# Will this change to a Trainium2 kernel pass its check?

The kernel runs 3 model parts in a row (f5, fnetb, gmlpl) on the 8 cores of one Trainium2 chip. It is written with Tile and Bass and kept as a source tree under src/, which a build step joins into one file. The check builds it, runs it in the instruction-level simulator with the race detector on, and compares the outputs with a reference. The source before the change passes.

## The change

~~~diff
--- a/src/common/exchange.py
+++ b/src/common/exchange.py
@@ -1,3 +1,4 @@
+from src.common.order import until
 ALL = [list(range(8))]
 class Exchange:
     def __init__(self, tc):
@@ -5,15 +6,18 @@
     def ready(self, *outs, sends=1):
         self.block = self.tc.collective(replica_groups=ALL, shared_outs=list(outs), sems=sends)
         self.cc, self.sent = self.block.__enter__(), 0
-    def _send(self, parts, how, sizes):
-        got = self.cc.sems[self.sent]
-        inc = sum(self.cc.remote_dma_broadcast_einops(out, mine, remote_sem=got, sizes=sizes, **{how: p}) for out, mine, p in parts)
+    def _send(self, parts, how, sizes, behind=None):
+        got, inc = self.cc.sems[self.sent], 0
+        for out, mine, pattern in parts:
+            inc += self.cc.remote_dma_broadcast_einops(out, mine, remote_sem=got, sizes=sizes, **{how: pattern})
+            if behind is not None:
+                until(self, self.cc.last_trigger.ins, behind)
         self.cc.wait_inc(got, inc, acquire=[out for out, _, _ in parts])
         self.sent += 1
         if self.sent == len(self.cc.sems):
             self.block.__exit__(None, None, None)
-    def gather(self, parts, **sizes):
-        self._send(parts, "repeat", sizes)
+    def gather(self, parts, behind=None, **sizes):
+        self._send(parts, "repeat", sizes, behind)
     def scatter(self, parts, **sizes):
         self._send(parts, "rearrange", sizes)
 
--- a/src/common/norm.py
+++ b/src/common/norm.py
@@ -4,7 +4,7 @@
     nc = k.nc
     for i, piece in enumerate(pieces):
         nc.vector.bn_stats(out=raw[:, i, :], in_=piece)
-    nc.vector.bn_aggr(out=mv, in_=raw[:, : len(pieces), :])
+    return nc.vector.bn_aggr(out=mv, in_=raw[:, : len(pieces), :])
 def rstd(k, out, var, eps, then=None):
     k.tables.activate(out, var, ACT.Sqrt, bias=eps)
     if then is not None:
--- a/src/common/weights.py
+++ b/src/common/weights.py
@@ -18,6 +18,7 @@
             slot = f"{self.name}{s}"
             mine = range(2 * s, min(2 * s + 2, self.tiles))
             k.stream.load(slot, [(k[slot][:, :, t % 2, :], src[t]) for t in mine], queue)
-    def view(self, k, t, block):
-        return k[f"{self.name}{t // 2}"][:, block, t % 2, :]
+    def view(self, k, t, block, count=1):
+        tile = k[f"{self.name}{t // 2}"]
+        return tile[:, block, t % 2, :] if count == 1 else tile[:, block : block + count, t % 2, :]
 
--- a/src/f5/attend.py
+++ b/src/f5/attend.py
@@ -1,6 +1,7 @@
 from src.common.arena import BankRing
 from src.common.ctx import ACT, ALU, AX
 from src.f5.config import HALF, SCALE, TILES
+from src.f5.qkv import values
 UNITS = [(h, th) for h in range(2) for th in range(2)]
 def maxima(k, unit, m, ring):
     (h, th), nc = unit, k.nc
@@ -52,10 +53,14 @@
     def ahead(i):
         if i < len(tiles):
             maxima(k, *tiles[i], small)
-    accs, steps = {}, [(u, r) for u in range(4) for r in range(3)]
+    accs, steps, rest = {}, [(u, r) for u in range(4) for r in range(3)], BankRing(k.arena, (2, 3))
     for i in range(3):
         ahead(i)
+        if i < 2:
+            values(k, 2 + i, rest)
     row(k, UNITS[0], small)
+    values(k, 4, rest)
+    values(k, 5, rest)
     ahead(3)
     for i, (u, r) in enumerate(steps):
         scores(k, UNITS[u], 2 * r, wide)
--- a/src/f5/config.py
+++ b/src/f5/config.py
@@ -7,9 +7,9 @@
 SCALE = 0.125
 HALF = T // 2
 W_MOD = Matrix("f5.wmod", KD, 2, 384)
-W_O = Matrix("f5.wo", KD, 2, 512)
-W_UP = Matrix("f5.wup", KD, 4, 512)
-W_DOWN = Matrix("f5.wdown", KH, 2, 512)
+W_O = Matrix("f5.wo", KD, 4, 256)
+W_UP = Matrix("f5.wup", KD, 8, 256)
+W_DOWN = Matrix("f5.wdown", KH, 4, 256)
 SHIFT1, SCALE1, GATE1, SHIFT2, SCALE2, GATE2 = range(6)
 SHARDS = {
     "f5_w_mod": (None, ("core_a", "core_b", "hbm")),
--- a/src/f5/ffn.py
+++ b/src/f5/ffn.py
@@ -26,7 +26,7 @@
             nc.vector.tensor_scalar(out=out, in0=src, scalar1=scale, scalar2=shift, op0=ALU.mult, op1=ALU.add)
 def up(k, m):
     ps = k.arena.bank(m % 6)[:, 0, :OWN]
-    pairs = [(W_UP.view(k, t, m // 4)[:, 128 * (m % 4) : 128 * (m % 4) + 128], k["f5.h2T"][:, t, :]) for t in range(KD)]
+    pairs = [(W_UP.view(k, t, m // 2)[:, 128 * (m % 2) : 128 * (m % 2) + 128], k["f5.h2T"][:, t, :]) for t in range(KD)]
     accumulate(k, ps, pairs)
     k.tables.activate(k["f5.hidT"][:, m, :], ps, ACT.Gelu_apprx_tanh, bias=k["f5.bup"][:, m : m + 1])
 def down(k, ps, tiles):
@@ -35,7 +35,7 @@
             lhs, rhs = bias.pair(k, "f5.down", OWN, 512 * n, 512)
             k.nc.tensor.matmul(ps[n], lhsT=lhs, rhs=rhs, start=True, stop=False)
         for t in tiles:
-            k.nc.tensor.matmul(ps[n], lhsT=k["f5.hidT"][:, t, :], rhs=W_DOWN.view(k, t, n), start=False, stop=t == KH - 1)
+            k.nc.tensor.matmul(ps[n], lhsT=k["f5.hidT"][:, t, :], rhs=W_DOWN.view(k, t, 2 * n, 2), start=False, stop=t == KH - 1)
 def run(k):
     norm(k)
     ps = [k.arena.bank(6 + n)[:OWN, 0, :] for n in range(2)]
--- a/src/f5/front.py
+++ b/src/f5/front.py
@@ -7,48 +7,48 @@
     consts.rest(k)
     blank(k)
     ps = k.arena.bank(0, 2)
-    mod.matvec(k, ps)
-    mod.send(k, ps)
-    for q in range(6):
-        angles.spread(k, q)
-    k.exchange.ready(k["f5.all"][:])
     norm1.stats(k, 0)
     norm1.stats(k, 1)
     norm1.scales(k, 0)
     norm1.shift(k, 1)
     norm1.shift(k, 0)
+    mod.matvec(k, ps, range(0, 4))
     norm1.stats(k, 2)
     norm1.flip(k, 1)
     norm1.flip(k, 0)
-    angles.flip(k, 0)
     norm1.stats(k, 3)
     norm1.scales(k, 2)
     norm1.shift(k, 3)
     norm1.shift(k, 2)
-    angles.flip(k, 1)
+    mod.matvec(k, ps, range(4, 8))
+    mod.send(k, ps)
+    for q in range(6):
+        angles.spread(k, q)
+    k.exchange.ready(k["f5.all"][:])
     columns(k, k["f5.cols"], k["f5.rows"], mod.ROWS, 2)
     norm1.stats(k, 4)
     norm1.flip(k, 3)
     warm(k, 0.4, 1)
     norm1.flip(k, 2)
-    angles.flip(k, 2)
-    mod.take(k)
     norm1.stats(k, 5)
     norm1.scales(k, 4)
     norm1.shift(k, 5)
     norm1.shift(k, 4)
-    angles.flip(k, 3)
+    for q in range(3):
+        angles.flip(k, q)
     warm(k, 0.8, 1)
     norm1.flip(k, 5)
     warm(k, 0.4, 1)
     norm1.flip(k, 4)
-    angles.flip(k, 4)
-    angles.flip(k, 5)
+    for q in range(3, 6):
+        angles.flip(k, q)
+    warm(k, 0.6, 1)
+    mod.take(k)
 def blank(k):
     nc = k.nc
     for h in range(2):
         for name, row in (("q", 0.0), ("k", -1.0)):
-            nc.vector.memset(k[f"f5.{name}{h}"][64:128, :], 0.0)
-            nc.vector.memset(k[f"f5.{name}{h}"][64:65, :], row)
-        nc.vector.memset(k["f5.v"][:, :, h, 64 - 64 * h : 128 - 64 * h], 1.0)
+            nc.gpsimd.memset(k[f"f5.{name}{h}"][64:128, :], 0.0)
+            nc.gpsimd.memset(k[f"f5.{name}{h}"][64:65, :], row)
+        nc.gpsimd.memset(k["f5.v"][:, :, h, 64 - 64 * h : 128 - 64 * h], 1.0)
 
--- a/src/f5/hand.py
+++ b/src/f5/hand.py
@@ -1,6 +1,6 @@
-def gather(k):
+def gather(k, behind):
     y, pattern = k["f5.y"], "R (j i) c -> S (R i) j c"
-    k.exchange.gather([(k["f5.side"][:], y[0:64, 768:1024], pattern), (k["f5.low"][:], y[64:96, :], pattern)], i=16)
+    k.exchange.gather([(k["f5.side"][:], y[0:64, 768:1024], pattern), (k["f5.low"][:], y[64:96, :], pattern)], behind, i=16)
 def store(k):
     out = k.outs[0].rearrange("(j p) c -> p j c", p=128)
     k.nc.sync.dma_start(out=out[:, 2:6, 0:768], in_=k["fb.x0"][:])
--- a/src/f5/load.py
+++ b/src/f5/load.py
@@ -4,11 +4,11 @@
 def first(k):
     ins, sync, scalar = k.ins, k.nc.sync, k.nc.scalar
     load_rows(k, k["f5.cond"], [(0, ins["f5_cond"][0, :])], sync)
-    for s in range(W_MOD.count):
-        W_MOD.load(k, ins["f5_w_mod"], [s], (sync, scalar)[s % 2])
     x = ins["f5_x"].rearrange("(q p) d -> q p d", p=128)
     for q in range(TILES):
-        k.stream.load(f"f5.x{q}", [(k[f"f5.x{q}"][:], x[q])], (sync, scalar)[q % 2])
+        k.stream.load(f"f5.x{q}", [(k[f"f5.x{q}"][:], x[q])], scalar)
+        if q < W_MOD.count:
+            W_MOD.load(k, ins["f5_w_mod"], [q])
     for i, name in enumerate(("cos", "sin")):
         sync.dma_start(out=k["f5.cs"][:, i, :, :], in_=ins[f"f5_{name}"].rearrange("(q p) e -> p q e", p=128))
     parts = [ins[f"f5_w_{name}"].rearrange("(k p) n -> p k n", p=128) for name in "qkv"]
--- a/src/f5/mod.py
+++ b/src/f5/mod.py
@@ -8,8 +8,8 @@
     k.tables.activate(out[:, 0, :], cols[:], ACT.Tanh, scale=0.5)
     nc.vector.tensor_scalar(out=out[:, 1, :], in0=out[:, 0, :], scalar1=0.5, scalar2=0.5, op0=ALU.mult, op1=ALU.add)
     nc.vector.tensor_tensor(out=k["f5.silub"][:], in0=out[:, 1, :], in1=cols[:], op=ALU.mult)
-def matvec(k, ps):
-    for t in range(KD):
+def matvec(k, ps, tiles):
+    for t in tiles:
         for half in range(2):
             k.nc.tensor.matmul(
                 ps[0:1, half, :384], lhsT=k["f5.silub"][:, t : t + 1], rhs=W_MOD.view(k, t, half), start=t == 0, stop=t == KD - 1
--- a/src/f5/proj.py
+++ b/src/f5/proj.py
@@ -21,10 +21,11 @@
     for n in range(2):
         cut = slice(512 * n, 512 * n + 512)
         ps = k.arena.bank(4 + n)[:OWN, 0, :]
-        pairs = [(k["f5.all"][:, t, :], W_O.view(k, t, n)) for t in range(KD)]
-        done = accumulate(k, ps, [bias.pair(k, "f5.o", OWN, 512 * n, 512)] + pairs)
+        pairs = [(k["f5.all"][:, t, :], W_O.view(k, t, 2 * n, 2)) for t in range(KD)]
+        first = accumulate(k, ps, [bias.pair(k, "f5.o", OWN, 512 * n, 512)] + pairs[:1], stop=False)
         if n == 0:
-            k.stream.hold(done)
+            k.stream.hold(first)
+        accumulate(k, ps, pairs[1:], start=False)
         gated(k, ps, 0, cut, k["f5.own"], k["f5.xa"])
         k.nc.vector.bn_stats(out=k["f5.stat2"][:, 6 * n : 6 * n + 6], in_=k["f5.xa"][:, cut])
 
--- a/src/f5/qkv.py
+++ b/src/f5/qkv.py
@@ -1,7 +1,7 @@
 from src.common.ctx import ACT, ALU
 from src.common.pe import accumulate
 from src.common.rows import columns
-from src.f5.config import HALF, KD, KH, TILES
+from src.f5.config import HALF, KD, KH
 def fold(k):
     nc, w = k.nc, k["f5.wqkv"]
     for t in range(KD):
@@ -50,8 +50,7 @@
     project(k, 1, 1, ring)
     rotate(k, 1, 0, ring)
     values(k, 0, ring)
+    values(k, 1, ring)
     rotate(k, 1, 1, ring)
-    for m in range(1, TILES):
-        values(k, m, ring)
     columns(k, k["f5.bup"], k["f5.urows"], KH, 7)
 
--- a/src/fnetb/config.py
+++ b/src/fnetb/config.py
@@ -3,10 +3,10 @@
 OWN, HALF = 64, 384
 KD, KH = D // 128, H // 128
 HH = H // 2
-W_COS = Matrix("fb.cosd", KD, 2, HALF)
-W_SIN = Matrix("fb.sind", KD, 2, HALF)
-W_UP = [Matrix(f"fb.wup{n}.", KD, 6, 512) for n in range(2)]
-W_DOWN = [Matrix(f"fb.wdown{n}.", KH, 2, HALF) for n in range(2)]
+W_COS = Matrix("fb.cosd", KD, 4, 192)
+W_SIN = Matrix("fb.sind", KD, 4, 192)
+W_UP = [Matrix(f"fb.wup{n}.", KD, 12, 256) for n in range(2)]
+W_DOWN = [Matrix(f"fb.wdown{n}.", KH, 4, 192) for n in range(2)]
 NORMS = ("a0", "b0", "a1", "b1")
 SHARDS = {}
 
--- a/src/fnetb/ffn.py
+++ b/src/fnetb/ffn.py
@@ -16,7 +16,7 @@
                 lhs, rhs = bias.pair(k, f"fb.up{n}", 64, HH * h + 512 * b, 512)
             else:
                 side, c = divmod(i - 1, 3)
-                lhs, rhs = k["fb.x1T"][:, c, 64 * side : 64 * side + 64], W_UP[n].view(k, i - 1, 3 * h + b)
+                lhs, rhs = k["fb.x1T"][:, c, 64 * side : 64 * side + 64], W_UP[n].view(k, i - 1, 6 * h + 2 * b, 2)
             k.nc.tensor.matmul(ps[64 * h : 64 * h + 64, :], lhsT=lhs, rhs=rhs, start=i == 0, stop=i == KD)
     k.tables.activate(k["fb.hid"][:, b, :], ps, ACT.Gelu_apprx_tanh)
 def flip(k, b):
@@ -29,7 +29,7 @@
         side, i = divmod(t, KH // 2)
         for h in range(2):
             k.nc.tensor.matmul(
-                ps[64 * h : 64 * h + 64, :], lhsT=k["fb.hidT"][:, i, 64 * side : 64 * side + 64], rhs=W_DOWN[n].view(k, t, h),
+                ps[64 * h : 64 * h + 64, :], lhsT=k["fb.hidT"][:, i, 64 * side : 64 * side + 64], rhs=W_DOWN[n].view(k, t, 2 * h, 2),
                 start=t == 0, stop=t == KH - 1,
             )
 def run(k, n):
--- a/src/fnetb/hand.py
+++ b/src/fnetb/hand.py
@@ -6,17 +6,18 @@
         k.exchange.gather([(k["fb.x0"][:, :, cut], y[0:64, cut], BY_TOKEN)], i=16)
     for h in range(2):
         k.nc.vector.tensor_copy(out=k["fb.own"][64 * h : 64 * h + 64, :], in_=y[0:64, 384 * h : 384 * h + 384])
-def rows(k, out, first, last):
+def rows(k, out, first, last, behind=None):
     x2 = k["fb.x2"]
-    k.exchange.gather([(out[:, :, 384 * h : 384 * h + 384], x2[64 * h + first : 64 * h + last, :], BY_TOKEN) for h in range(2)], i=16)
+    parts = [(out[:, :, 384 * h : 384 * h + 384], x2[64 * h + first : 64 * h + last, :], BY_TOKEN) for h in range(2)]
+    k.exchange.gather(parts, behind, i=16)
 def again(k):
     for h in range(2):
         out = k["fb.x1"][:, :, 384 * h : 384 * h + 384]
         k.exchange.gather([(out, k["fb.x2"][64 * h : 64 * h + 64, :], BY_TOKEN)], i=16)
 def leave(k):
     rows(k, k["g.x"], 32, 64)
-def gather(k):
-    rows(k, k["fb.out"], 0, 32)
+def gather(k, behind):
+    rows(k, k["fb.out"], 0, 32, behind)
 def store(k):
     out = k.outs[1].rearrange("(j p) c -> p j c", p=128)
     k.nc.sync.dma_start(out=out[:, 2:4, :], in_=k["g.x"][:])
--- a/src/fnetb/mix.py
+++ b/src/fnetb/mix.py
@@ -21,7 +21,7 @@
     for s, w in enumerate((W_COS, W_SIN)):
         for h in range(2):
             k.nc.tensor.matmul(
-                ps[64 * h : 64 * h + 64, :], lhsT=k["fb.ab"][:, c, 64 * s : 64 * s + 64], rhs=w.view(k, c, h),
+                ps[64 * h : 64 * h + 64, :], lhsT=k["fb.ab"][:, c, 64 * s : 64 * s + 64], rhs=w.view(k, c, 2 * h, 2),
                 start=c + s == 0, stop=c == KD - 1 and s == 1,
             )
 def run(k, n):
@@ -30,5 +30,5 @@
     ps = k.arena.bank(4)[:, 0, :HALF]
     for c in range(KD):
         channels(k, ps, c)
-    k.nc.vector.tensor_tensor(out=k["fb.z"][:], in0=ps, in1=k["fb.own"][:], op=ALU.add)
+    return k.nc.vector.tensor_tensor(out=k["fb.z"][:], in0=ps, in1=k["fb.own"][:], op=ALU.add)
 
--- a/src/gmlpl/config.py
+++ b/src/gmlpl/config.py
@@ -3,9 +3,9 @@
 CH = H // 8
 KD = D // 128
 KC = CH // 128
-W_U = Matrix("g.wu", KD, 1, CH)
-W_V = Matrix("g.wv", KD, 1, CH)
-W_OUT = Matrix("g.wout", KC, 2, 512)
+W_U = Matrix("g.wu", KD, 3, 128)
+W_V = Matrix("g.wv", KD, 3, 128)
+W_OUT = Matrix("g.wout", KC, 4, 256)
 SHARDS = {
     "gmlpl_g_s0": (("core_a", "core_b", "hbm"),),
     "gmlpl_b_s0": (("core_a", "core_b", "hbm"),),
--- a/src/gmlpl/inner.py
+++ b/src/gmlpl/inner.py
@@ -10,8 +10,8 @@
 def norm(k):
     nc, x, st, xn = k.nc, k["g.x"], k["g.stat"], k["g.xn"]
     for j in range(2):
-        pieces = [x[:, j, 256 * c : 256 * c + 256] for c in (0, 1, 2, 0)]
-        moments(k, st[:, j, 24:26], st[:, j, 0:24].rearrange("p (c s) -> p c s", s=6), pieces)
+        pieces = [x[:, j, 0:512], x[:, j, 512:768], x[:, j, 0:256]]
+        first = moments(k, st[:, j, 24:26], st[:, j, 0:18].rearrange("p (c s) -> p c s", s=6), pieces)
     rstd(k, st[:, :, 26:27], st[:, :, 25:26], k["c.eps"][:, 1:2], ACT.Gelu_apprx_tanh)
     offset(k, st[:, :, 27:28], st[:, :, 24:25], st[:, :, 26:27])
     center_act(k, xn[:, 1, :], x[:, 1, :], st[:, 1, 26:27], st[:, 1, 27:28])
@@ -27,11 +27,12 @@
             nc.scalar.activation(out=k["g.hT"][:, t, :], in_=src, func=ACT.Identity, scale=gain, bias=shift)
         else:
             nc.vector.tensor_scalar(out=k["g.hT"][:, t, :], in0=src, scalar1=gain, scalar2=shift, op0=ALU.mult, op1=ALU.add)
+    return first
 def gate_half(k):
     nc, v = k.nc, k["g.v"]
     for j in range(2):
         ps = k.arena.bank(3 + j)[:, 0, :CH]
-        pairs = [(k["g.hT"][:, t, 128 * j : 128 * j + 128], W_V.view(k, t, 0)) for t in range(KD)]
+        pairs = [(k["g.hT"][:, t, 128 * j : 128 * j + 128], W_V.view(k, t, 0, 3)) for t in range(KD)]
         accumulate(k, ps, [bias.pair(k, "g.v", 128, 0, CH)] + pairs)
         k.tables.activate(v[:, j, :], ps, ACT.Gelu_apprx_tanh)
         nc.vector.bn_stats(out=k["g.bn"][:, j, :], in_=v[:, j, :])
@@ -39,7 +40,7 @@
 def other_half(k):
     for m in range(KC):
         ps = k.arena.bank(5 + m)[:, 0, :256]
-        accumulate(k, ps, [(W_U.view(k, t, 0)[:, 128 * m : 128 * m + 128], k["g.hT"][:, t, :]) for t in range(KD)])
+        accumulate(k, ps, [(W_U.view(k, t, m), k["g.hT"][:, t, :]) for t in range(KD)])
         k.tables.activate(k["g.uT"][:, m, :], ps, ACT.Gelu_apprx_tanh, bias=column(k, "b_in0", m))
     k.tables.swap(ACT.Sqrt)
 
--- a/src/gmlpl/outer.py
+++ b/src/gmlpl/outer.py
@@ -24,7 +24,7 @@
         for n in range(2):
             ps = k.arena.bank(3 + 2 * j + n)[:, 0, :]
             cut = slice(512 * n, 512 * n + 512)
-            accumulate(k, ps, [(k["g.gated"][:, m, 128 * j : 128 * j + 128], W_OUT.view(k, m, n)) for m in range(KC)])
+            accumulate(k, ps, [(k["g.gated"][:, m, 128 * j : 128 * j + 128], W_OUT.view(k, m, 2 * n, 2)) for m in range(KC)])
             if n:
                 nc.vector.tensor_copy(out=part[:, j, cut], in_=ps)
             else:
--- a/src/schedule.py
+++ b/src/schedule.py
@@ -53,15 +53,15 @@
     position.mask(k)
     ffn.run(k)
     fb_hand.enter(k)
-    hand.gather(k)
-    k.exchange.ready(k["fb.x1"][:], sends=2)
     fb_mix.prepare(k)
     fb_load.spread(k, 6)
     warm(k, 2.5, 5)
 def fnetb(k):
     for n in range(2):
-        fb_mix.run(k, n)
+        mixed = fb_mix.run(k, n)
         if n == 0:
+            hand.gather(k, mixed)
+            k.exchange.ready(k["fb.x1"][:], sends=2)
             fb_load.down(k, 0, 1)
             fb_load.up(k, 1)
         else:
@@ -80,11 +80,11 @@
         else:
             fb_norm.run(k, "b1", k["fb.x2"][:])
             fb_hand.leave(k)
-            fb_hand.gather(k)
-            k.exchange.ready(k["g.bns"][:])
             warm(k, 2.5, 5)
 def gmlpl(k):
-    inner.norm(k)
+    first = inner.norm(k)
+    fb_hand.gather(k, first)
+    k.exchange.ready(k["g.bns"][:])
     hand.store(k)
     inner.gate_half(k)
     k.exchange.ready(k["g.parts"][:])
~~~

## Review

The diff makes exchange.py import until from src.common.order and moves values() of tiles 2 to 5 into attend.py with BankRing(k.arena, (2, 3)). The first question is where until, BankRing and values are defined and used in src.

~~~text
$ grep -rnE 'until\(|BankRing|values\(|last_trigger|\.hold\(|common\.order|def bank|def accumulate|exchange\.ready|warm\(' src
src/schedule.py:3:from src.common.arena import Arena, BankRing
src/schedule.py:33:    k.exchange.ready(k["f5.modrows"][:])
src/schedule.py:42:    qkv.run(k, BankRing(k.arena, range(7)))
src/schedule.py:46:    k.exchange.ready(k["fb.x0"][:], k["f5.side"][:], k["f5.low"][:], sends=3)
src/schedule.py:48:    warm(k, 0.6, 2)
src/schedule.py:57:    k.exchange.ready(k["fb.x1"][:], sends=2)
src/schedule.py:60:    warm(k, 2.5, 5)
src/schedule.py:77:            k.exchange.ready(k["g.x"][:], k["fb.out"][:], sends=2)
src/schedule.py:79:            warm(k, 2.0, 5)
src/schedule.py:84:            k.exchange.ready(k["g.bns"][:])
src/schedule.py:85:            warm(k, 2.5, 5)
src/schedule.py:90:    k.exchange.ready(k["g.parts"][:])
src/schedule.py:95:    k.exchange.ready(k["g.out"][:])
src/common/arena.py:62:    def bank(self, first, count=1, dtype=F32):
src/common/arena.py:66:class BankRing:
src/common/stream.py:1:from src.common.order import until
src/common/stream.py:13:                until(self.k, self.k.tc.active_crit_inst, self.gate)
src/common/order.py:3:def until(k, later, earlier):
src/common/pe.py:2:def accumulate(k, out, pairs, start=True, stop=True):
src/common/pe.py:10:def warm(k, us, bank):
src/fnetb/mix.py:15:        k.stream.hold(done)
src/fnetb/norm.py:10:    warm(k, 1.5, 7)
src/build.py:68:        self.imports = list(dict.fromkeys([m for m, _, _ in self.names.values()] + list(self.modules.values())))
src/build.py:170:    for m in LOADED.values():
src/f5/proj.py:27:            k.stream.hold(done)
src/f5/front.py:14:    k.exchange.ready(k["f5.all"][:])
src/f5/front.py:32:    warm(k, 0.4, 1)
src/f5/front.py:41:    warm(k, 0.8, 1)
src/f5/front.py:43:    warm(k, 0.4, 1)
src/f5/mod.py:23:    k.stream.hold(nc.vector.tensor_tensor(out=mod[:], in0=ps[:, 0, :48], in1=k["f5.cols"][:, 0:48], op=ALU.add))
src/f5/ffn.py:16:    warm(k, 1.0, 0)
src/f5/attend.py:1:from src.common.arena import BankRing
src/f5/attend.py:50:    small, wide = BankRing(k.arena, (0, 1)), BankRing(k.arena, (4, 6), 2)
src/f5/qkv.py:31:def values(k, m, ring):
src/f5/qkv.py:52:    values(k, 0, ring)
src/f5/qkv.py:55:        values(k, m, ring)
~~~

The grep put BankRing at src/common/arena.py:66, until at src/common/order.py:3 and values at src/f5/qkv.py:31; attend.py:50 already has BankRing(k.arena, (0, 1)) and BankRing(k.arena, (4, 6), 2). Hazards so far: banks 2 and 3 shared with accs, bytes, until's order, the late exchange.ready. How does arena.py place memory, and what do bank and BankRing return?

~~~text
$ cat -n src/common/arena.py | sed -n '1,80p'
1	import random
2	from dataclasses import dataclass
3	from concourse import mybir
4	F32, BF16 = mybir.dt.float32, mybir.dt.bfloat16
5	SBUF_BYTES = 206 * 1024
6	BANK_BYTES = 2048
7	WIDTH = {F32: 4, BF16: 2}
8	@dataclass(frozen=True)
9	class Slot:
10	    name: str
11	    shape: tuple
12	    dtype: object
13	    first: str
14	    last: str
15	    @property
16	    def nbytes(self):
17	        size = WIDTH[self.dtype]
18	        for n in self.shape[1:]:
19	            size *= n
20	        return -(-size // 32) * 32
21	def pack(slots, index):
22	    at, done = {}, []
23	    for s in slots:
24	        lo, hi = index[s.first], index[s.last]
25	        spot = 0
26	        for a, b in sorted((a, b) for a, b, i, j in done if i <= hi and lo <= j):
27	            if spot + s.nbytes <= a:
28	                break
29	            spot = max(spot, b)
30	        if spot + s.nbytes > SBUF_BYTES:
31	            return None
32	        at[s.name] = spot
33	        done.append((spot, spot + s.nbytes, lo, hi))
34	    return at
35	def place(slots, order):
36	    index = {stage: i for i, stage in enumerate(order)}
37	    for i, stage in enumerate(order):
38	        live = sum(s.nbytes for s in slots if index[s.first] <= i <= index[s.last])
39	        assert live <= SBUF_BYTES, f"{stage} needs {live} bytes of {SBUF_BYTES}"
40	    for seed in range(400):
41	        noise = random.Random(seed)
42	        span = {s.name: (index[s.last] - index[s.first] + 1) * (1 + (noise.random() if seed else 0)) for s in slots}
43	        at = pack(sorted(slots, key=lambda s: (-span[s.name], -s.nbytes)), index)
44	        if at:
45	            return at
46	    raise AssertionError("no packing found: shorten the life of some slots")
47	class Arena:
48	    def __init__(self, sbuf, psum, slots, order):
49	        self.sbuf, self.psum = sbuf, psum
50	        self.slots = {s.name: s for s in slots}
51	        assert len(self.slots) == len(slots), "two slots have the same name"
52	        self.at = place(slots, order)
53	        self.live = {}
54	    def __getitem__(self, name):
55	        if name not in self.live:
56	            self.live[name] = self.fresh(name)
57	        return self.live[name]
58	    def fresh(self, name):
59	        s, flat = self.slots[name], name.replace(".", "_")
60	        self.live[name] = self.sbuf.tile(list(s.shape), s.dtype, name=flat, tag=flat, offset=self.at[name])
61	        return self.live[name]
62	    def bank(self, first, count=1, dtype=F32):
63	        name = f"bank{first}_{count}_{'f' if dtype == F32 else 'h'}"
64	        shape = [128, count, BANK_BYTES // WIDTH[dtype]]
65	        return self.psum.tile(shape, dtype, name=name, tag=name, offset=first * BANK_BYTES)
66	class BankRing:
67	    def __init__(self, arena, firsts, count=1):
68	        self.arena, self.firsts, self.count, self.turn = arena, list(firsts), count, 0
69	    def next(self, dtype=F32):
70	        first = self.firsts[self.turn % len(self.firsts)]
71	        self.turn += 1
72	        return self.arena.bank(first, self.count, dtype)
~~~

arena.py packs each slot by its first and last stage (lines 21 to 46), so a slot's bytes may go to another tensor after its last stage; values now also runs from attend.py. From the qkv.py hunk: which slots does values read and write?

~~~text
$ cat -n src/f5/qkv.py | sed -n '1,60p'
1	from src.common.ctx import ACT, ALU
2	from src.common.pe import accumulate
3	from src.common.rows import columns
4	from src.f5.config import HALF, KD, KH, TILES
5	def fold(k):
6	    nc, w = k.nc, k["f5.wqkv"]
7	    for t in range(KD):
8	        if t % 3 == 2:
9	            nc.scalar.activation(out=k["f5.wf"][:, :, t, :], in_=w[:, :, t, :], func=ACT.Copy, scale=k["f5.scale"][:, 0, t : t + 1])
10	        else:
11	            nc.vector.tensor_scalar_mul(k["f5.wf"][:, :, t, :], w[:, :, t, :], k["f5.scale"][:, 0, t : t + 1])
12	    ps = k.arena.bank(7)
13	    for i in range(3):
14	        accumulate(k, ps[:, 0, i : i + 1], [(w[:, i, t, :], k["f5.shiftb"][:, t : t + 1]) for t in range(KD)])
15	    nc.vector.tensor_tensor(out=k["f5.bqkv"][:], in0=ps[:, 0, 0:3], in1=k["f5.cols"][:, 48:51], op=ALU.add)
16	def project(k, i, j, ring):
17	    cut, raw = slice(HALF * j, HALF * j + HALF), k["f5.raw"]
18	    ps = ring.next()
19	    accumulate(k, ps[:, 0, :HALF], [(k["f5.wf"][:, i, t, :], k["f5.hT"][:, t, cut]) for t in range(KD)])
20	    k.nc.scalar.activation(out=raw[:, i, cut], in_=ps[:, 0, :HALF], func=ACT.Identity, bias=k["f5.bqkv"][:, i : i + 1])
21	    k.nc.vector.tensor_tensor(out=k["f5.rot"][:, j, 0, :], in0=raw[:, i, cut], in1=k["f5.cosT"][:, 0, cut], op=ALU.mult)
22	def rotate(k, i, j, ring):
23	    cut, nc = slice(HALF * j, HALF * j + HALF), k.nc
24	    ps = ring.next()
25	    nc.tensor.matmul(ps[:, 0, :HALF], lhsT=k["c.turn"][:], rhs=k["f5.raw"][:, i, cut], start=True, stop=True)
26	    a, b = k["f5.rot"][:, j, 0, :], k["f5.rot"][:, j, 1, :]
27	    nc.vector.tensor_tensor(out=b, in0=ps[:, 0, :HALF], in1=k["f5.cosT"][:, 1, cut], op=ALU.mult)
28	    for h in range(2):
29	        lanes = slice(64 * h, 64 * h + 64)
30	        nc.vector.tensor_tensor(out=k[f"f5.{'qk'[i]}{h}"][0:64, cut], in0=a[lanes], in1=b[lanes], op=ALU.add)
31	def values(k, m, ring):
32	    nc, bv = k.nc, k["f5.bv"]
33	    if m == 0:
34	        ps = ring.next()
35	        spread = k["f5.bqkv"][:, 2:3].broadcast_to([128, 128])
36	        nc.tensor.matmul(ps[:, 0, :128], lhsT=spread, rhs=k["c.idf"][:], start=True, stop=True)
37	        nc.scalar.copy(out=bv[:], in_=ps[:, 0, :128])
38	    ps = ring.next()
39	    accumulate(k, ps[:, 0, :128], [(k["f5.hT"][:, t, 128 * m : 128 * m + 128], k["f5.wf"][:, 2, t, :]) for t in range(KD)])
40	    for h in range(2):
41	        cut = slice(64 * h, 64 * h + 64)
42	        nc.vector.tensor_tensor(out=k["f5.v"][:, m, h, cut], in0=ps[:, 0, cut], in1=bv[:, cut], op=ALU.add)
43	def run(k, ring):
44	    fold(k)
45	    project(k, 0, 0, ring)
46	    project(k, 0, 1, ring)
47	    rotate(k, 0, 0, ring)
48	    project(k, 1, 0, ring)
49	    rotate(k, 0, 1, ring)
50	    project(k, 1, 1, ring)
51	    rotate(k, 1, 0, ring)
52	    values(k, 0, ring)
53	    rotate(k, 1, 1, ring)
54	    for m in range(1, TILES):
55	        values(k, m, ring)
56	    columns(k, k["f5.bup"], k["f5.urows"], KH, 7)
~~~

values reads f5.hT, f5.wf and f5.bv and writes f5.v (lines 31 to 42); run now leaves tiles 2 to 5 to attend.py. Up to which stage do f5.hT, f5.wf and f5.bv keep their bytes, and which slot lines begin at a stage called attend?

~~~text
$ grep -rnE '"f5\.(hT|wf|bv|v|raw|rot|bqkv|wqkv|xn)"|attend' src
src/schedule.py:8:from src.f5 import attend, ffn, front, hand, load, plan, proj, qkv
src/schedule.py:18:ORDER = ["start", "f5.front", "f5.qkv", "f5.attend", "f5.proj", "f5.up", "f5.down", "f5.hand"]
src/schedule.py:45:    attend.run(k)
src/fnetb/plan.py:6:    Slot("fb.ct", (128, 512), BF16, "f5.attend", "f5.hand"),
src/fnetb/plan.py:8:    Slot("fb.vec", (2, 10, HALF), BF16, "f5.attend", "f5.hand"),
src/fnetb/plan.py:14:    *[Slot(f"fb.x{n}", (128, 4, 768), BF16, first, last) for n, first, last in ((0, "f5.attend", "g.in"), (1, "f5.hand", "fb.mix1"))],
src/f5/norm1.py:17:    st, xn, x = k["f5.stat"][:, q, :], k["f5.xn"][:, q % 3, :], k[f"f5.x{q}"][:]
src/f5/norm1.py:25:        transpose(k, ps[:, t, :], k["f5.xn"][:, q % 3, 128 * t : 128 * t + 128])
src/f5/norm1.py:26:    out, src = columns_of(k["f5.hT"][:], q), ps.rearrange("p k (s i) -> p k s i", s=8)
src/f5/front.py:53:        nc.vector.memset(k["f5.v"][:, :, h, 64 - 64 * h : 128 - 64 * h], 1.0)
src/f5/plan.py:12:    Slot("f5.wqkv", (128, 3, KD, 128), BF16, "start", "f5.qkv"),
src/f5/plan.py:28:    Slot("f5.xn", (128, 3, 1024), BF16, "f5.front", "f5.front"),
src/f5/plan.py:29:    Slot("f5.hT", (128, KD, T), BF16, "f5.front", "f5.qkv"),
src/f5/plan.py:32:    Slot("f5.wf", (128, 3, KD, 128), BF16, "f5.qkv", "f5.qkv"),
src/f5/plan.py:33:    Slot("f5.bqkv", (128, 3), F32, "f5.qkv", "f5.qkv"),
src/f5/plan.py:34:    Slot("f5.bv", (128, 128), F32, "f5.qkv", "f5.qkv"),
src/f5/plan.py:35:    Slot("f5.raw", (128, 2, T), BF16, "f5.qkv", "f5.qkv"),
src/f5/plan.py:36:    Slot("f5.rot", (128, 2, 2, HALF), BF16, "f5.qkv", "f5.qkv"),
src/f5/plan.py:37:    Slot("f5.q0", (128, T), BF16, "start", "f5.attend"),
src/f5/plan.py:38:    Slot("f5.q1", (128, T), BF16, "start", "f5.attend"),
src/f5/plan.py:39:    Slot("f5.k0", (128, T), BF16, "start", "f5.attend"),
src/f5/plan.py:40:    Slot("f5.k1", (128, T), BF16, "start", "f5.attend"),
src/f5/plan.py:41:    Slot("f5.v", (128, TILES, 2, 128), BF16, "start", "f5.attend"),
src/f5/plan.py:42:    Slot("f5.max", (128, 4, 3, 2), F32, "f5.attend", "f5.attend"),
src/f5/plan.py:43:    Slot("f5.maxb", (128, 4, 3), BF16, "f5.attend", "f5.attend"),
src/f5/plan.py:44:    Slot("f5.p0", (128, TILES, HALF), BF16, "f5.attend", "f5.attend"),
src/f5/plan.py:45:    Slot("f5.p1", (128, TILES, HALF), BF16, "f5.attend", "f5.attend"),
src/f5/plan.py:46:    Slot("f5.sum", (128, T), F32, "f5.attend", "f5.attend"),
src/f5/plan.py:47:    Slot("f5.mix", (128, T), BF16, "f5.attend", "f5.proj"),
src/f5/plan.py:56:    Slot("f5.side", (128, 4, 256), BF16, "f5.attend", "g.in"),
src/f5/plan.py:57:    Slot("f5.low", (128, 2, 1024), BF16, "f5.attend", "g.in"),
src/f5/attend.py:33:            acc, lhsT=k["f5.v"][:, r + j, h, :], rhs=k[f"f5.p{th}"][:, r + j, :], start=r + j == 0, stop=r + j == TILES - 1
src/f5/load.py:15:    k.stream.load("f5.wqkv", [(k["f5.wqkv"][:, i, :, :], part) for i, part in enumerate(parts)])
src/f5/qkv.py:6:    nc, w = k.nc, k["f5.wqkv"]
src/f5/qkv.py:9:            nc.scalar.activation(out=k["f5.wf"][:, :, t, :], in_=w[:, :, t, :], func=ACT.Copy, scale=k["f5.scale"][:, 0, t : t + 1])
src/f5/qkv.py:11:            nc.vector.tensor_scalar_mul(k["f5.wf"][:, :, t, :], w[:, :, t, :], k["f5.scale"][:, 0, t : t + 1])
src/f5/qkv.py:15:    nc.vector.tensor_tensor(out=k["f5.bqkv"][:], in0=ps[:, 0, 0:3], in1=k["f5.cols"][:, 48:51], op=ALU.add)
src/f5/qkv.py:17:    cut, raw = slice(HALF * j, HALF * j + HALF), k["f5.raw"]
src/f5/qkv.py:19:    accumulate(k, ps[:, 0, :HALF], [(k["f5.wf"][:, i, t, :], k["f5.hT"][:, t, cut]) for t in range(KD)])
src/f5/qkv.py:20:    k.nc.scalar.activation(out=raw[:, i, cut], in_=ps[:, 0, :HALF], func=ACT.Identity, bias=k["f5.bqkv"][:, i : i + 1])
(47 lines in all)
~~~

src/f5/plan.py lines 29, 32 and 34 end f5.hT, f5.wf and f5.bv at f5.qkv and the diff leaves plan.py alone, so values 2 to 5 use them one stage late. From the attend.py hunk: which slots first used in f5.attend are written before values 5, and do accs share banks 2 and 3?

~~~text
$ cat -n src/f5/attend.py | sed -n '1,80p'
1	from src.common.arena import BankRing
2	from src.common.ctx import ACT, ALU, AX
3	from src.f5.config import HALF, SCALE, TILES
4	UNITS = [(h, th) for h in range(2) for th in range(2)]
5	def maxima(k, unit, m, ring):
6	    (h, th), nc = unit, k.nc
7	    cut = slice(HALF * th + 128 * m, HALF * th + 128 * m + 128)
8	    for j in range(2):
9	        ps = ring.next()[:, 0, :HALF]
10	        nc.tensor.matmul(ps, lhsT=k[f"f5.q{h}"][:, cut], rhs=k[f"f5.k{h}"][:, HALF * j : HALF * j + HALF], start=True, stop=True)
11	        nc.vector.tensor_reduce(out=k["f5.max"][:, 2 * h + th, m, j : j + 1], in_=ps, axis=AX.X, op=ALU.max)
12	def row(k, unit, ring):
13	    (h, th), nc = unit, k.nc
14	    at = 2 * h + th
15	    nc.vector.tensor_reduce(out=k["f5.maxb"][:, at, :], in_=k["f5.max"][:, at, :, :], axis=AX.X, op=ALU.max)
16	    ps = ring.next()
17	    for m in range(3):
18	        nc.tensor.matmul(
19	            ps[64:65, 0, 128 * m : 128 * m + 128], lhsT=k["f5.maxb"][:, at, m : m + 1], rhs=k["c.idb"][:], start=True, stop=True
20	        )
21	    nc.scalar.copy(out=k[f"f5.q{h}"][64:65, HALF * th : HALF * th + HALF], in_=ps[64:65, 0, :HALF])
22	def scores(k, unit, r, ring):
23	    (h, th), nc = unit, k.nc
24	    ps = ring.next()
25	    for j in range(2):
26	        keys = k[f"f5.k{h}"][:, 128 * (r + j) : 128 * (r + j) + 128]
27	        nc.tensor.matmul(ps[:, j, :HALF], lhsT=keys, rhs=k[f"f5.q{h}"][:, HALF * th : HALF * th + HALF], start=True, stop=True)
28	    k.tables.activate(k[f"f5.p{th}"][:, r : r + 2, :], ps[:, :, :HALF], ACT.Exp, scale=SCALE)
29	def mix(k, unit, r, acc):
30	    h, th = unit
31	    for j in range(2):
32	        k.nc.tensor.matmul(
33	            acc, lhsT=k["f5.v"][:, r + j, h, :], rhs=k[f"f5.p{th}"][:, r + j, :], start=r + j == 0, stop=r + j == TILES - 1
34	        )
35	def halves(unit, acc):
36	    return (acc[64 * x : 64 * x + 64, :] for x in ((0, 1) if unit[0] == 0 else (1, 0)))
37	def place(unit):
38	    h, th = unit
39	    return slice(64 * h, 64 * h + 64), slice(HALF * th, HALF * th + HALF)
40	def invert(k, unit, acc, step):
41	    rec = k["f5.sum"][place(unit)]
42	    if step == 0:
43	        k.tables.activate(rec, [*halves(unit, acc)][1], ACT.Ln)
44	    else:
45	        k.tables.activate(rec, rec, ACT.Exp, scale=-1.0)
46	def normalize(k, unit, acc):
47	    at = place(unit)
48	    k.nc.vector.tensor_tensor(out=k["f5.mix"][at], in0=[*halves(unit, acc)][0], in1=k["f5.sum"][at], op=ALU.mult)
49	def run(k):
50	    small, wide = BankRing(k.arena, (0, 1)), BankRing(k.arena, (4, 6), 2)
51	    tiles = [(unit, m) for unit in UNITS for m in range(3)]
52	    def ahead(i):
53	        if i < len(tiles):
54	            maxima(k, *tiles[i], small)
55	    accs, steps = {}, [(u, r) for u in range(4) for r in range(3)]
56	    for i in range(3):
57	        ahead(i)
58	    row(k, UNITS[0], small)
59	    ahead(3)
60	    for i, (u, r) in enumerate(steps):
61	        scores(k, UNITS[u], 2 * r, wide)
62	        if r == 0:
63	            accs[u] = k.arena.bank(2 + u % 2)[:, 0, :HALF]
64	        ahead(4 + i)
65	        if i:
66	            v, s = steps[i - 1]
67	            mix(k, UNITS[v], 2 * s, accs[v])
68	        if r < 2 and u > 0:
69	            invert(k, UNITS[u - 1], accs[u - 1], r)
70	        if r == 1 and u < 3:
71	            row(k, UNITS[u + 1], small)
72	        if r == 2 and u > 0:
73	            normalize(k, UNITS[u - 1], accs[u - 1])
74	    mix(k, UNITS[3], 4, accs[3])
75	    invert(k, UNITS[3], accs[3], 0)
76	    invert(k, UNITS[3], accs[3], 1)
77	    k.tables.swap(ACT.Sqrt)
78	    normalize(k, UNITS[3], accs[3])
79	    k.exchange.scatter([(k["f5.all"][:], k["f5.mix"][:], "R p (S t) -> S p R t")])
~~~

attend.py writes f5.max in maxima (line 11) and f5.maxb in row (line 15) before the moved values 4 and 5, while f5.p0 and f5.p1 come later in scores; accs take banks 2 and 3 only from line 63. From the schedule.py hunk: what is loaded between qkv.run and the end of attend.run, and with what slot list is Arena built?

~~~text
$ cat -n src/schedule.py | sed -n '14,88p'
14	from src.fnetb import plan as fb_plan
15	from src.gmlpl import inner, outer, position
16	from src.gmlpl import load as g_load
17	from src.gmlpl import plan as g_plan
18	ORDER = ["start", "f5.front", "f5.qkv", "f5.attend", "f5.proj", "f5.up", "f5.down", "f5.hand"]
19	ORDER += [f"fb.{stage}{n}" for n in range(2) for stage in ("mix", "up", "down")] + ["g.in", "g.out", "end"]
20	SLOTS = consts.SLOTS + bias.SLOTS + plan.SLOTS + fb_plan.SLOTS + g_plan.SLOTS
21	ENGINES = {getattr(mybir.EngineType, name) for name in ("PE", "Activation", "DVE", "Pool", "SP")}
22	def run(k):
23	    with k.tc.sbuf_pool(name="arena", bufs=1) as sbuf, k.tc.psum_pool(name="banks", bufs=1) as psum:
24	        k.arena = Arena(sbuf, psum, SLOTS, ORDER)
25	        k.exchange, k.stream, k.tables = Exchange(k.tc), Stream(k), Tables(k)
26	        with k.tc.manual_schedule(engines=ENGINES):
27	            f5(k)
28	            fnetb(k)
29	            gmlpl(k)
30	def f5(k):
31	    consts.identity(k)
32	    load.first(k)
33	    k.exchange.ready(k["f5.modrows"][:])
34	    bias.clear(k)
35	    front.run(k)
36	    load.second(k)
37	    load.biases(k)
38	    fb_load.biases(k)
39	    g_load.biases(k)
40	    load.small(k)
41	    fb_load.fourier(k)
42	    qkv.run(k, BankRing(k.arena, range(7)))
43	    fb_load.rows(k)
44	    fb_load.vectors(k)
45	    attend.run(k)
46	    k.exchange.ready(k["fb.x0"][:], k["f5.side"][:], k["f5.low"][:], sends=3)
47	    proj.gate(k, 0, 0)
48	    warm(k, 0.6, 2)
49	    proj.run(k)
50	    fb_load.up(k, 0)
51	    fb_load.down(k, 0, 0)
52	    g_load.small(k)
53	    position.mask(k)
54	    ffn.run(k)
55	    fb_hand.enter(k)
56	    hand.gather(k)
57	    k.exchange.ready(k["fb.x1"][:], sends=2)
58	    fb_mix.prepare(k)
59	    fb_load.spread(k, 6)
60	    warm(k, 2.5, 5)
61	def fnetb(k):
62	    for n in range(2):
63	        fb_mix.run(k, n)
64	        if n == 0:
65	            fb_load.down(k, 0, 1)
66	            fb_load.up(k, 1)
67	        else:
68	            fb_load.down(k, 1, 0)
69	            fb_load.down(k, 1, 1)
70	            g_load.weights(k)
71	        fb_norm.run(k, f"a{n}", k["fb.xa"][:], k["fb.res"][:], k["fb.bb"][:, n, :])
72	        fb_ffn.enter(k)
73	        fb_ffn.run(k, n)
74	        if n == 0:
75	            fb_norm.run(k, "b0", k["fb.x2"][:], k["fb.own"][:], k["fb.b_b0"][:])
76	            fb_hand.again(k)
77	            k.exchange.ready(k["g.x"][:], k["fb.out"][:], sends=2)
78	            position.prepare(k)
79	            warm(k, 2.0, 5)
80	        else:
81	            fb_norm.run(k, "b1", k["fb.x2"][:])
82	            fb_hand.leave(k)
83	            fb_hand.gather(k)
84	            k.exchange.ready(k["g.bns"][:])
85	            warm(k, 2.5, 5)
86	def gmlpl(k):
87	    inner.norm(k)
88	    hand.store(k)
~~~

schedule.py runs fb_load.rows and fb_load.vectors (lines 43, 44) before attend.run, under manual_schedule, with SLOTS of five lists (line 20). Whether f5.max, f5.maxb or such a load lands on f5.hT, f5.wf or f5.bv decides the matter. What shapes and lives does f5/plan.py give all its slots?

~~~text
$ cat -n src/f5/plan.py | sed -n '1,80p'
1	from src.common.arena import BF16, F32, Slot
2	from src.f5.config import HALF, KD, KH, OWN, T, TILES, W_DOWN, W_MOD, W_O, W_UP
3	SLOTS = [
4	    Slot("f5.cond", (KD, 128), BF16, "start", "f5.front"),
5	    Slot("f5.urows", (KH, 128), BF16, "f5.front", "f5.qkv"),
6	    Slot("f5.bup", (128, KH), F32, "f5.qkv", "f5.down"),
7	    Slot("f5.ccols", (128, KD), F32, "start", "f5.front"),
8	    Slot("f5.rows", (64, 128), BF16, "start", "f5.front"),
9	    Slot("f5.cols", (128, 64), F32, "f5.front", "f5.qkv"),
10	    *W_MOD.slots("start", "f5.front"),
11	    *[Slot(f"f5.x{q}", (128, 1024), BF16, "start", "f5.front") for q in range(TILES)],
12	    Slot("f5.wqkv", (128, 3, KD, 128), BF16, "start", "f5.qkv"),
13	    Slot("f5.cs", (128, 2, TILES, 32), BF16, "start", "f5.front"),
14	    Slot("f5.own", (OWN, 1024), BF16, "f5.front", "f5.proj"),
15	    *W_O.slots("f5.qkv", "f5.proj"),
16	    *W_UP.slots("f5.qkv", "f5.up"),
17	    *W_DOWN.slots("f5.qkv", "f5.down"),
18	    Slot("f5.silu", (128, 3, KD), F32, "f5.front", "f5.front"),
19	    Slot("f5.silub", (128, KD), BF16, "f5.front", "f5.front"),
20	    Slot("f5.modrow", (1, 768), F32, "f5.front", "f5.front"),
21	    Slot("f5.modrows", (48, 128), F32, "start", "f5.front"),
22	    Slot("f5.mod", (128, 48), F32, "f5.front", "f5.down"),
23	    Slot("f5.scale", (128, 2, KD), F32, "f5.front", "f5.up"),
24	    Slot("f5.shiftb", (128, KD), BF16, "f5.front", "f5.qkv"),
25	    Slot("f5.gate", (OWN, 2, 1024), F32, "f5.proj", "f5.down"),
26	    Slot("f5.two", (128, 2, KD), BF16, "f5.proj", "f5.up"),
27	    Slot("f5.stat", (128, TILES, 24), F32, "f5.front", "f5.front"),
28	    Slot("f5.xn", (128, 3, 1024), BF16, "f5.front", "f5.front"),
29	    Slot("f5.hT", (128, KD, T), BF16, "f5.front", "f5.qkv"),
30	    Slot("f5.spread", (128, TILES, 2, 128), BF16, "f5.front", "f5.front"),
31	    Slot("f5.cosT", (128, 2, T), BF16, "f5.front", "f5.qkv"),
32	    Slot("f5.wf", (128, 3, KD, 128), BF16, "f5.qkv", "f5.qkv"),
33	    Slot("f5.bqkv", (128, 3), F32, "f5.qkv", "f5.qkv"),
34	    Slot("f5.bv", (128, 128), F32, "f5.qkv", "f5.qkv"),
35	    Slot("f5.raw", (128, 2, T), BF16, "f5.qkv", "f5.qkv"),
36	    Slot("f5.rot", (128, 2, 2, HALF), BF16, "f5.qkv", "f5.qkv"),
37	    Slot("f5.q0", (128, T), BF16, "start", "f5.attend"),
38	    Slot("f5.q1", (128, T), BF16, "start", "f5.attend"),
39	    Slot("f5.k0", (128, T), BF16, "start", "f5.attend"),
40	    Slot("f5.k1", (128, T), BF16, "start", "f5.attend"),
41	    Slot("f5.v", (128, TILES, 2, 128), BF16, "start", "f5.attend"),
42	    Slot("f5.max", (128, 4, 3, 2), F32, "f5.attend", "f5.attend"),
43	    Slot("f5.maxb", (128, 4, 3), BF16, "f5.attend", "f5.attend"),
44	    Slot("f5.p0", (128, TILES, HALF), BF16, "f5.attend", "f5.attend"),
45	    Slot("f5.p1", (128, TILES, HALF), BF16, "f5.attend", "f5.attend"),
46	    Slot("f5.sum", (128, T), F32, "f5.attend", "f5.attend"),
47	    Slot("f5.mix", (128, T), BF16, "f5.attend", "f5.proj"),
48	    Slot("f5.all", (128, 8, OWN), BF16, "f5.front", "f5.proj"),
49	    Slot("f5.t", (OWN, 1024), F32, "f5.proj", "f5.down"),
50	    Slot("f5.xa", (OWN, 1024), F32, "f5.proj", "f5.down"),
51	    Slot("f5.stat2", (OWN, 24), F32, "f5.proj", "f5.up"),
52	    Slot("f5.xn2", (OWN, 1024), BF16, "f5.proj", "f5.up"),
53	    Slot("f5.h2T", (128, KD, OWN), BF16, "f5.up", "f5.up"),
54	    Slot("f5.hidT", (128, KH, OWN), BF16, "f5.up", "f5.down"),
55	    Slot("f5.y", (OWN, 1024), BF16, "f5.down", "fb.mix0"),
56	    Slot("f5.side", (128, 4, 256), BF16, "f5.attend", "g.in"),
57	    Slot("f5.low", (128, 2, 1024), BF16, "f5.attend", "g.in"),
58	]
~~~

f5/plan.py gives f5.hT 8*768*2 = 12288 bytes if KD is 8 and T 768, and makes f5.max 96 and f5.maxb 32 bytes, each in f5.attend alone, so they may reuse f5.hT, f5.wf or f5.bv. arena.py packs all lists together, line 20 of schedule.py: which slots do the other plans add?

~~~text
$ grep -rnE 'Slot\(f?"(fb|[^f])|Slot\([^"f]|Slot\(f"[^f]|\.slots\("|def slots|return \[Slot|^(T|D|H|OWN|TILES|KD|KH)\b.*=|fb\.(ct|vec|x2|out)"' src
src/gmlpl/config.py:2:T, D, H = 256, 1024, 3072
src/gmlpl/config.py:4:KD = D // 128
src/gmlpl/plan.py:4:    *W_U.slots("fb.mix1", "g.in"),
src/gmlpl/plan.py:5:    *W_V.slots("fb.mix1", "g.in"),
src/gmlpl/plan.py:6:    *W_OUT.slots("fb.mix1", "g.out"),
src/gmlpl/plan.py:7:    Slot("g.rows", (32, 128), BF16, "f5.proj", "fb.mix1"),
src/gmlpl/plan.py:8:    Slot("g.cols", (128, N_ROWS), F32, "fb.down0", "g.out"),
src/gmlpl/plan.py:9:    Slot("g.wp", (128, 2, 256), BF16, "f5.proj", "fb.mix1"),
src/gmlpl/plan.py:10:    Slot("g.wpT", (128, 2, 256), BF16, "fb.down0", "g.out"),
src/gmlpl/plan.py:11:    Slot("g.small", (1, 1024), F32, "f5.proj", "fb.mix1"),
src/gmlpl/plan.py:12:    Slot("g.smallb", (1, 1024), BF16, "f5.proj", "fb.mix1"),
src/gmlpl/plan.py:13:    Slot("g.ones", (128, 1), BF16, "fb.down0", "fb.mix1"),
src/gmlpl/plan.py:14:    Slot("g.add", (128, KC, 256), F32, "fb.down0", "g.out"),
src/gmlpl/plan.py:15:    Slot("g.bout", (128, 128), BF16, "f5.proj", "g.out"),
src/gmlpl/plan.py:16:    Slot("g.x", (128, 2, 768), BF16, "fb.down0", "g.out"),
src/gmlpl/plan.py:17:    Slot("g.x8", (128, 2, 1024), BF16, "g.in", "g.out"),
src/gmlpl/plan.py:18:    Slot("g.stat", (128, 2, 32), F32, "g.in", "g.out"),
src/gmlpl/plan.py:19:    Slot("g.xn", (128, 2, 768), BF16, "g.in", "g.in"),
src/gmlpl/plan.py:20:    Slot("g.hT", (128, KD, 256), BF16, "g.in", "g.in"),
src/gmlpl/plan.py:21:    Slot("g.v", (128, 2, CH), F32, "g.in", "g.out"),
src/gmlpl/plan.py:22:    Slot("g.uT", (128, KC, 256), BF16, "g.in", "g.out"),
src/gmlpl/plan.py:23:    Slot("g.bn", (128, 2, 6), F32, "g.in", "g.in"),
src/gmlpl/plan.py:24:    Slot("g.bns", (128, 2, 8, 6), F32, "fb.mix1", "g.out"),
src/gmlpl/plan.py:25:    Slot("g.vn", (128, 2, CH), BF16, "g.out", "g.out"),
src/gmlpl/plan.py:26:    Slot("g.side", (128, KC, 256), F32, "g.out", "g.out"),
src/gmlpl/plan.py:27:    Slot("g.gated", (128, KC, 256), BF16, "g.out", "g.out"),
src/gmlpl/plan.py:28:    Slot("g.part", (128, 2, 1024), BF16, "g.out", "g.out"),
src/gmlpl/plan.py:29:    Slot("g.parts", (128, 8, 2, 128), BF16, "fb.mix1", "g.out"),
src/gmlpl/plan.py:30:    Slot("g.res", (128, 2, 128), F32, "g.out", "g.out"),
src/gmlpl/plan.py:31:    Slot("g.y", (128, 2, 128), BF16, "g.out", "g.out"),
src/gmlpl/plan.py:32:    Slot("g.out", (128, 2, 1024), BF16, "fb.mix1", "end"),
src/schedule.py:75:            fb_norm.run(k, "b0", k["fb.x2"][:], k["fb.own"][:], k["fb.b_b0"][:])
src/schedule.py:77:            k.exchange.ready(k["g.x"][:], k["fb.out"][:], sends=2)
src/schedule.py:81:            fb_norm.run(k, "b1", k["fb.x2"][:])
src/common/bias.py:3:SLOTS = [Slot("c.bias", (128, 4096), BF16, "start", "end")]
src/common/consts.py:4:    Slot("c.idf", (128, 128), F32, "start", "end"),
src/common/consts.py:5:    Slot("c.idb", (128, 128), BF16, "start", "end"),
src/common/consts.py:6:    Slot("c.zero", (128, 512), BF16, "start", "end"),
src/common/consts.py:7:    Slot("c.turn", (128, 128), BF16, "start", "f5.qkv"),
src/common/consts.py:8:    Slot("c.eps", (128, 2), F32, "start", "end"),
(88 lines in all)
~~~

The list gave the gmlpl and bias slots and lines 4 to 8 of consts.py, but its 40 lines stopped before fnetb/plan.py, of which an earlier list had shown fb.ct, fb.vec and fb.x0 as starting at f5.attend. Which fnetb slots are live in f5.qkv and f5.attend, and until which stage do fb.x2 and fb.out last, which the moved gather of fnetb/hand.py uses?

~~~text
$ cat -n src/fnetb/plan.py | sed -n '1,60p'
1	from src.common.arena import BF16, F32, Slot
2	from src.fnetb.config import HALF, KD, NORMS, W_COS, W_DOWN, W_SIN, W_UP
3	SLOTS = [
4	    *W_COS.slots("f5.qkv", "fb.mix1"),
5	    *W_SIN.slots("f5.qkv", "fb.mix1"),
6	    Slot("fb.ct", (128, 512), BF16, "f5.attend", "f5.hand"),
7	    Slot("fb.cst", (128, 4, 128), BF16, "f5.down", "fb.mix1"),
8	    Slot("fb.vec", (2, 10, HALF), BF16, "f5.attend", "f5.hand"),
9	    *[Slot(f"fb.{v}_{n}", (128, HALF), BF16, "f5.down", "fb.down1") for v in "gb" for n in NORMS],
10	    *W_UP[0].slots("f5.proj", "fb.up0"),
11	    *W_DOWN[0].slots("f5.up", "fb.down0", "fb.mix0"),
12	    *W_UP[1].slots("fb.mix0", "fb.up1"),
13	    *W_DOWN[1].slots("fb.mix1", "fb.down1"),
14	    *[Slot(f"fb.x{n}", (128, 4, 768), BF16, first, last) for n, first, last in ((0, "f5.attend", "g.in"), (1, "f5.hand", "fb.mix1"))],
15	    Slot("fb.own", (128, HALF), F32, "f5.hand", "fb.mix1"),
16	    Slot("fb.ab", (128, KD, 128), BF16, "fb.mix0", "fb.mix1"),
17	    Slot("fb.z", (128, HALF), F32, "fb.mix0", "fb.down1"),
18	    Slot("fb.stat", (128, 16), F32, "fb.mix0", "fb.down1"),
19	    Slot("fb.xg", (128, HALF), F32, "fb.mix0", "fb.down1"),
20	    Slot("fb.xa", (128, HALF), BF16, "fb.mix0", "fb.down1"),
21	    Slot("fb.res", (128, HALF), F32, "fb.mix0", "fb.down1"),
22	    Slot("fb.bb", (128, 2, HALF), F32, "f5.down", "fb.down1"),
23	    Slot("fb.x1T", (128, 3, 128), BF16, "fb.mix0", "fb.up1"),
24	    Slot("fb.hid", (128, 3, 512), BF16, "fb.up0", "fb.up1"),
25	    Slot("fb.hidT", (128, 12, 128), BF16, "fb.up0", "fb.down1"),
26	    Slot("fb.x2", (128, HALF), BF16, "fb.down0", "g.in"),
27	    Slot("fb.out", (128, 2, 768), BF16, "fb.mix1", "g.out"),
28	]
~~~

With arena.py:43, a first-fit pass places f5.wf ending where fb.cosd starts, likely 256 bytes past the end of f5.side, a hole that f5.max takes in f5.attend. What does Tile do when a tile with an offset overlaps an older tile that is used again later?

~~~text
$ grep -rnE 'overlap|released tile|after release|use.after|stale|evict' lib/concourse/tile.py
(library or docs, not printed)
~~~

The grep pointed to lib/concourse/tile.py lines 78, 596, 2147 and 2149, which name overlapping views and an overlaps flag but did not show what happens to an older tile. From the offset argument in arena.py:60: do the docs say what releases a tile, and whether a later tile at its bytes waits for, or invalidates, it?

~~~text
$ grep -rnE '(overlap|offset=|same bytes|releas).*(tile|slot|pool|wait|dead|read)|(tile|slot).*(overlap|releas|dead)' docs
(library or docs, not printed)
~~~

The docs grep pointed to docs/trainium-docs/programming-models/02-tile.md lines 48 and 281: hand-placed tiles may overlap and Tile adds waits, and, inside one pool, a write on bytes of an older tile has to wait for the users of that older tile. What does Tile do if the older tile, likely f5.wf, is read again after the newer one, likely f5.max, is written?

~~~text
$ cat -n docs/trainium-docs/programming-models/02-tile.md | sed -n '38,64p'
(library or docs, not printed)
~~~

02-tile.md lines 48 and 62 answered: a tile's first write waits for the last use of tiles earlier on its bytes, and one instruction reading the old and writing the new stops the compile as a deadlock. Neither line says whether a read of the old tile in an instruction after the new tile's first write ends in a deadlock. Still open: until and last_trigger in exchange.py, load queues, weight views. Does the check end in a deadlock?

## Verdict

1. The change moves values 2 to 5 from qkv.run into attend.run. They read f5.wf, f5.hT and f5.bv (qkv.py:31-42), whose lives plan.py:29, 32 and 34 still end at f5.qkv.
2. Before, these reads preceded each write of attend.py. Now maxima writes f5.max (attend.py:11) ahead of values 2, and row writes f5.maxb (line 15) ahead of values 4.
3. arena.py:21-46 packs by longest life, then size. In f5.attend, fb.x0, f5.low, f5.side (6144 + 4096 + 2048 = 12288 bytes) likely lie together; g.bout (256) starts only at f5.proj, so a 256-byte hole follows, before fb.cosd. In f5.qkv that range, 12544 bytes, holds f5.wqkv 6144, c.turn 256 and likely f5.wf 6144, an exact fit. f5.max (96) and f5.maxb (32) likely take the hole: f5.wf's last 256 bytes, its values block of tile 7. Seed 0 and KD = 8 are inferred, not printed.
4. By 02-tile.md:48, f5.max's first write waits for f5.wf's last use, values 5. Under manual_schedule (schedule.py:26) values 4 and 5 stand behind row's matmuls, which need f5.maxb, hence f5.max. The waits close a cycle.
5. Banks 2 and 3 are taken by accs only from attend.py:63, after values 5. fb.x2 lives to g.in and f5.y to fb.mix0, covering the late gathers.
6. Open: until on the Exchange, load queues, weight views. The cycle weighs most: deadlock.

Forecast: deadlock.

## The check

~~~text
tile_stack_f5_fnetb_gmlpl.py: 39 modules, 1277 lines
E   concourse.bass_interp.DeadlockException: Deadlock detected!
E   Tile f5_max_742 (needed by I-743, InstTensorReduce from src/f5/attend.py:12) is waiting for a slot of tag 'f5_max' (without tag= or offset=, a tile's tag is its name) of pool 'arena' (bufs=1); live tiles on the bytes of that tag's free slots: f5_wf_588.
E   Tile bank0_1_f_758 (needed by I-759, InstMatmult from src/f5/attend.py:11) is waiting for a slot of tag 'bank0_1_f' (without tag= or offset=, a tile's tag is its name) of pool 'banks' (bufs=1); all of that tag's slots are held by bank0_1_f_740.
E   If the tiles on a line above must be live at the same time, raise bufs= for their tag or give some of them another tag.
E   If tiles on the same bytes must be live at the same time, give one of them other bytes, for example with offset= or a larger ring window.
Core 0 deadlocked waiting for tile slot f5_max_742 (space=SB, bytes=12288, tag=Some("f5_max_arena_97")) in I-743
Core 0 deadlocked waiting for tile slot bank0_1_f_758 (space=PSUM, bytes=262144, tag=Some("bank0_1_f_banks_100")) in I-759
(cores stuck: [0]; every core's waits and its program are in check.log)
1 failed
~~~

## Finding the cause

The run answered yes: a deadlock at the build, with f5_max_742 waiting for bytes that f5_wf_588 still holds, and bank0_1_f_758 waiting for bank0_1_f_740. From these names in the output: which instructions does check.log show as the remaining users of f5_wf, f5_hT and f5_bv, and which other waits stand beside them?

~~~text
$ grep -rnE 'f5_wf_588|f5_max_742|f5_hT_[0-9]+.*(wait|releas)|f5_bv_[0-9]+.*(wait|releas)|waiting for' check.log
2:Core 0, ins I-746, InstTensorReduce from src/f5/attend.py:12 deadlocked waiting for instruction I-743, InstTensorReduce from src/f5/attend.py:12 to start in instruction I-746
3:Core 0, ins I-756, InstTensorTensor from src/f5/qkv.py:42 deadlocked waiting for instruction I-746, InstTensorReduce from src/f5/attend.py:12 to start in instruction I-756
4:Core 0, ins I-757, InstTensorTensor from src/f5/qkv.py:42 deadlocked waiting for instruction I-756, InstTensorTensor from src/f5/qkv.py:42 to start in instruction I-757
5:Core 0, ins I-760, InstTensorReduce from src/f5/attend.py:12 deadlocked waiting for instruction I-759, InstMatmult from src/f5/attend.py:11 to complete in instruction I-760
6:Core 0, ins I-760, InstTensorReduce from src/f5/attend.py:12 deadlocked waiting for instruction I-757, InstTensorTensor from src/f5/qkv.py:42 to start in instruction I-760
7:Core 0, ins I-762, InstMatmult from src/f5/attend.py:11 deadlocked waiting for instruction I-759, InstMatmult from src/f5/attend.py:11 to start in instruction I-762
8:Core 0, ins I-763, InstTensorReduce from src/f5/attend.py:12 deadlocked waiting for instruction I-762, InstMatmult from src/f5/attend.py:11 to complete in instruction I-763
9:Core 0, ins I-763, InstTensorReduce from src/f5/attend.py:12 deadlocked waiting for instruction I-760, InstTensorReduce from src/f5/attend.py:12 to start in instruction I-763
10:Core 0, ins I-765, InstMatmult from src/common/pe.py:5 deadlocked waiting for instruction I-762, InstMatmult from src/f5/attend.py:11 to start in instruction I-765
11:Core 0, ins I-766, InstMatmult from src/common/pe.py:5 deadlocked waiting for instruction I-765, InstMatmult from src/common/pe.py:5 to start in instruction I-766
12:Core 0, ins I-767, InstMatmult from src/common/pe.py:5 deadlocked waiting for instruction I-766, InstMatmult from src/common/pe.py:5 to start in instruction I-767
13:Core 0, ins I-768, InstMatmult from src/common/pe.py:5 deadlocked waiting for instruction I-767, InstMatmult from src/common/pe.py:5 to start in instruction I-768
14:Core 0, ins I-769, InstMatmult from src/common/pe.py:5 deadlocked waiting for instruction I-768, InstMatmult from src/common/pe.py:5 to start in instruction I-769
15:Core 0, ins I-770, InstMatmult from src/common/pe.py:5 deadlocked waiting for instruction I-769, InstMatmult from src/common/pe.py:5 to start in instruction I-770
16:Core 0, ins I-771, InstMatmult from src/common/pe.py:5 deadlocked waiting for instruction I-770, InstMatmult from src/common/pe.py:5 to start in instruction I-771
17:Core 0, ins I-772, InstMatmult from src/common/pe.py:5 deadlocked waiting for instruction I-771, InstMatmult from src/common/pe.py:5 to start in instruction I-772
18:Core 0, ins I-773, InstTensorTensor from src/f5/qkv.py:42 deadlocked waiting for instruction I-772, InstMatmult from src/common/pe.py:5 to complete in instruction I-773
[cut]
~~~

The log showed parts of the chain: I-746 waits for I-743, matmul I-765 at pe.py:5 for I-762 and that for I-759; the printed lines name neither f5_wf, f5_hT nor f5_bv. Does the kernel pass once the three slots that the moved values reads keep their bytes through f5.attend?

The message names f5_max_742, written by the reduce I-743 at attend.py:12 and waiting for bytes that f5_wf_588 holds. plan.py:32 ends f5.wf at f5.qkv, so the arena gave part of its bytes to f5.max, which starts at f5.attend. The change moved values 2 to 5 into attend.run, so f5.wf is still read after maxima 0. I-743 waits for the release of f5.wf. Matmul I-759 of maxima 1 waits for bank 0, which bank0_1_f_740 holds, likely until I-743 has read it. On the matmul queue I-762 waits for I-759, and I-765 at pe.py:5, likely a later values, waits for I-762. That read must precede the release. f5.hT and f5.bv, read by the same values, also end at f5.qkv.

~~~diff
--- a/src/f5/plan.py
+++ b/src/f5/plan.py
@@ -26,12 +26,12 @@
     Slot("f5.two", (128, 2, KD), BF16, "f5.proj", "f5.up"),
     Slot("f5.stat", (128, TILES, 24), F32, "f5.front", "f5.front"),
     Slot("f5.xn", (128, 3, 1024), BF16, "f5.front", "f5.front"),
-    Slot("f5.hT", (128, KD, T), BF16, "f5.front", "f5.qkv"),
+    Slot("f5.hT", (128, KD, T), BF16, "f5.front", "f5.attend"),
     Slot("f5.spread", (128, TILES, 2, 128), BF16, "f5.front", "f5.front"),
     Slot("f5.cosT", (128, 2, T), BF16, "f5.front", "f5.qkv"),
-    Slot("f5.wf", (128, 3, KD, 128), BF16, "f5.qkv", "f5.qkv"),
+    Slot("f5.wf", (128, 3, KD, 128), BF16, "f5.qkv", "f5.attend"),
     Slot("f5.bqkv", (128, 3), F32, "f5.qkv", "f5.qkv"),
-    Slot("f5.bv", (128, 128), F32, "f5.qkv", "f5.qkv"),
+    Slot("f5.bv", (128, 128), F32, "f5.qkv", "f5.attend"),
     Slot("f5.raw", (128, 2, T), BF16, "f5.qkv", "f5.qkv"),
     Slot("f5.rot", (128, 2, 2, HALF), BF16, "f5.qkv", "f5.qkv"),
     Slot("f5.q0", (128, T), BF16, "start", "f5.attend"),
~~~

The check likely passes: f5.max and f5.maxb get bytes apart from f5.wf, f5.hT and f5.bv, so the first reduce no longer waits for a later values. The extra bytes in f5.attend likely still pack. The until call on the Exchange and the load queues stay unread, so a second fault there is possible.

~~~text
tile_stack_f5_fnetb_gmlpl.py: 39 modules, 1277 lines
Relative error of output 0 in the simulator: 2.487e-03
Relative error of output 1 in the simulator: 3.924e-03
Relative error of output 2 in the simulator: 5.510e-03
1 passed
~~~

The fix was run again with one part left out at a time (lines of the changed kernel):
- src/f5/plan.py:29: not needed, the check passes without it.
- src/f5/plan.py:32: needed; without it: E   concourse.bass_interp.DeadlockException: Deadlock detected!
- src/f5/plan.py:34: not needed, the check passes without it.

What is left of the fix, which passes:

~~~diff
--- a/src/f5/plan.py
+++ b/src/f5/plan.py
@@ -29,7 +29,7 @@
     Slot("f5.hT", (128, KD, T), BF16, "f5.front", "f5.qkv"),
     Slot("f5.spread", (128, TILES, 2, 128), BF16, "f5.front", "f5.front"),
     Slot("f5.cosT", (128, 2, T), BF16, "f5.front", "f5.qkv"),
-    Slot("f5.wf", (128, 3, KD, 128), BF16, "f5.qkv", "f5.qkv"),
+    Slot("f5.wf", (128, 3, KD, 128), BF16, "f5.qkv", "f5.attend"),
     Slot("f5.bqkv", (128, 3), F32, "f5.qkv", "f5.qkv"),
     Slot("f5.bv", (128, 128), F32, "f5.qkv", "f5.qkv"),
     Slot("f5.raw", (128, 2, T), BF16, "f5.qkv", "f5.qkv"),
~~~

## Why

The change moves values for tiles 2 to 5 from qkv.run into attend.run, where they still read f5.wf. src/f5/plan.py:32 ended that slot at f5.qkv, and the arena gave bytes of it to f5.max, whose first write, in maxima, now precedes those reads. The build deadlocked: f5_max_742 waited for bytes held by f5_wf_588, bank0_1_f_758 for bank0_1_f_740, and matmul I-765 (pe.py:5), through I-762, for I-759, which needed bank0_1_f_758. No printed line closes the chain back to f5_wf_588. With f5.wf alone extended to f5.attend the check passed; leaving out that line alone from the three-line fix brought a deadlock back.

In these runs the build failed with f5.wf ending at f5.qkv while values in attend.run still read it, and held with all values ahead of attend.run or with f5.wf kept through f5.attend.

Read before the verdict: src/common/arena.py:1-80, src/f5/qkv.py:1-60, src/f5/attend.py:1-80, src/schedule.py:14-88, src/f5/plan.py:1-80, src/fnetb/plan.py:1-60, docs/trainium-docs/programming-models/02-tile.md:38-64.
